# Will this change to a Trainium2 kernel pass its check?

The kernel runs 4 model parts in a row (lintf, samvit, mingru, tinystar) on the 8 cores of one Trainium2 chip. It is written with Tile and Bass and kept as a source tree under src/, which a build step joins into one file. The check builds it, runs it in the instruction-level simulator with the race detector on, and compares the outputs with a reference. The source before the change passes.

## The change

~~~diff
--- a/src/common/consts.py
+++ b/src/common/consts.py
@@ -5,7 +5,7 @@
 PLAN = pack("const", 0, (FIRST, LAST), [
     ("ident", (128, 128), BF16),
     ("flip", (128, 224), BF16),
-    ("eps", (128, 2), F32),
+    ("eps", (128, 3), F32),
     ("ones", (128, 1), BF16),
     ("stat", (128, 2, 6), F32),
     ("mean", (128, 2), F32),
@@ -15,7 +15,7 @@
     pool, ident, flip = p.pool, p.t("ident"), p.t("flip")
     a = pool.memset(ident, 0.0)
     p.ident_ready = pool.after(a).affine_select(ident, ident, [[-1, 128]], ALU.not_equal, 1.0, base=0, channel_multiplier=1)
-    for i, value in enumerate(EPS):
+    for i, value in enumerate((*EPS, 0.5)):
         p.eps_ready = pool.memset(p.t("eps")[:, i : i + 1], value)
     pool.memset(p.t("ones"), 1.0)
     a = pool.memset(flip, 0.0)
--- a/src/mingru/scan.py
+++ b/src/mingru/scan.py
@@ -9,8 +9,8 @@
     mf, mu, my = chain(p, f, over(t("m.wf")), [pieces.there, p.stream.mark("m.wf", "m.wu", "m.wy"), [p.bank[b].free for b in (4, 5, 6)]]), chain(p, u, over(t("m.wu"))), chain(p, y, over(t("m.wy")))
     th, keep, feed, trail, side = (t("m." + n) for n in ("th", "keep", "feed", "trail", "side"))
     a = p.act.after(mf, columns_ready).activation(th, f, FN.Tanh, bias=cols[:, C.SHIFTED : C.SHIFTED + 1], scale=0.5)
-    k = p.dve.after(a).tensor_scalar(keep, th, 0.5, 0.5, ALU.mult, ALU.add)
-    b = p.pool.after(a).tensor_scalar(feed, th, -0.5, 0.5, ALU.mult, ALU.add)
+    k = p.act.after(a).activation(keep, th, FN.Identity, bias=p.t("eps")[:, 2:3], scale=0.5)
+    b = p.dve.after(a).tensor_scalar(feed, th, -0.5, 0.5, ALU.mult, ALU.add)
     d = p.dve.after(mu, b).scalar_tensor_tensor(feed, u, cols[:, C.BIAS_U : C.BIAS_U + 1], feed, ALU.add, ALU.mult)
     s = p.act.after(my).activation(side, y, FN.Silu)
     p.bank[4].free, p.bank[5].free, p.bank[6].free = a, d, s
--- a/src/schedule.py
+++ b/src/schedule.py
@@ -88,11 +88,9 @@
             warm.spin(p, 1, 1)
             y2 = m_mlp.stage(p, trail)
             t_query.prepare(p, pieces.here)
-            q, k, v = t_query.stage(p, y2)
-            y2 = m_mlp.output(p)
+            q, k, hT = t_query.stage(p, y2)
             outs = [(slots.by_fours(p.gathered[name]), lambda rank, name=name: t("m." + name)) for name in ("y1", "y2")]
-            exchange.to_first(p, "y1y2", outs, [y1, y2])
-            mT = t_attend.stage(p, q, k, v)
+            mT = t_attend.stage(p, q, k, hT, lambda: exchange.to_first(p, "y1y2", outs, [y1, m_mlp.output(p)]))
             h2 = t_mlp.project(p, mT)
             h2s = exchange.gather(p, "h2s", t("t.h2s"), t("t.h2T").rearrange("p k r -> p (k r)"), h2)
             for name in p.gathered:
--- a/src/tinystar/attend.py
+++ b/src/tinystar/attend.py
@@ -1,8 +1,7 @@
 from src.common.isa import ALU, FN, XY
 from src.common.turn import bf16
 from src.tinystar import config as C
-from src.tinystar.query import keep_values, new_values
-from src.tinystar.residual import early
+from src.tinystar.query import keep_values, new_rows, new_values
 ODD = 321
 MIX = 3
 def scores(p, g, q, k):
@@ -55,10 +54,11 @@
         d = p.dve.after(k).tensor_copy(t("t.mT")[64 * par : 64 * par + 64, :, :], by_seq[:, :, 6 * par : 6 * par + 6].rearrange("p b j -> p j b"))
     bank.free = d
     return d
-def stage(p, q, k, v):
+def stage(p, q, k, hT, gap):
     groups = range(C.GROUPS)
     raw = [scores(p, g, q, k) for g in groups]
-    new = new_values(p, v)
+    new = new_values(p, new_rows(p, hT))
+    gap()
     tops = [highest(p, g, raw[g]) for g in groups]
     marks = [raised(p, g, tops[g]) for g in groups]
     kept = [keep_values(p, part) for part in new]
@@ -69,6 +69,5 @@
         values(p, g, by_keys[g], None, range(5))
     for g in groups:
         m = values(p, g, None, kept, (5,))
-    early(p)
     return collected(p, m, p.dve.after(marks[-1]).reciprocal(p.t("t.inv"), p.t("t.tot")))
 
--- a/src/tinystar/config.py
+++ b/src/tinystar/config.py
@@ -4,9 +4,9 @@
 TOTAL = 96
 VOID = -32768.0
 GROUPS, PER_GROUP, PAD = 3, 4, 32
-GAIN_A, BIAS_A, GAIN_M, BIAS_M, BIAS_Q, BIAS_UP = range(0, 36, 6)
+GAIN_A, BIAS_A, GAIN_M, BIAS_M, BIAS_Q, BIAS_O, BIAS_UP = range(0, 42, 6)
 ORDER = (0, 1, 2, 3, 0, 1)
 ROW_O, ROW_DOWN, ROW_K, ROW_V = range(4)
-TALL = ("g_a", "b_a", "g_m", "b_m", "b_q", "b_up")
+TALL = ("g_a", "b_a", "g_m", "b_m", "b_q", "b_o", "b_up")
 COLS = (slice(0, 512), slice(512, 768))
 
--- a/src/tinystar/mlp.py
+++ b/src/tinystar/mlp.py
@@ -1,5 +1,5 @@
 from src.common.gelu import up_gelu
-from src.common.isa import FN
+from src.common.isa import ALU, FN
 from src.common.mm import bias_row, chain
 from src.common.thin import rows_again, turned_product, view
 from src.common.turn import bf16
@@ -9,10 +9,10 @@
 from src.tinystar.residual import B, TURNED, banks
 def project(p, mT):
     t, bank = p.t, p.bank[TURNED]
-    x1 = view(bank, 6, B)
-    m = turned_product(p, bank, t("t.wo"), [(k, t("t.mT")[:, k, :]) for k in range(6)], B, 6, [mT, p.stream.mark("t.wo")], onto=True)
-    xb = p.dve.after(m).tensor_copy(t("t.xb"), x1)
-    bank.free = p.dve.tensor_copy(t("t.cg"), x1)
+    product = view(bank, 6, B)
+    m = turned_product(p, bank, t("t.wo"), [(k, t("t.mT")[:, k, :]) for k in range(6)], B, 6, [mT, p.stream.mark("t.wo")])
+    xb = p.dve.after(m, p.res).tensor_tensor(t("t.xb"), product, t("t.res"), ALU.add)
+    bank.free = p.dve.tensor_tensor(t("t.cg"), product, t("t.res"), ALU.add)
     h2 = norm(p, t("t.h2T"), t("t.cg"), t("t.xb"), range(6), C.GAIN_M, C.BIAS_M, xb, bank.free)
     p.act.engine.preload_act_table(FN.Gelu_apprx_tanh)
     return h2
--- a/src/tinystar/plan.py
+++ b/src/tinystar/plan.py
@@ -3,8 +3,8 @@
 FIRST, A, M, S = "l_attend", "t_attend", "t_mlp", "t_sum"
 PLAN = [
     *pack("const", 4608, ("s_attend", S), [
-        ("t.cols", (128, 34), F32),
-        ("t.tall", (33, 128), BF16),
+        ("t.cols", (128, 40), F32),
+        ("t.tall", (39, 128), BF16),
         ("t.sel", (12, 96), BF16),
         ("t.swap", (128, 128), BF16),
     ]),
@@ -49,6 +49,7 @@
         ("t.mix", (128, 3, 64), BF16),
         ("t.x1", (12, 768), BF16),
         ("t.hid", (128, 3, 96), BF16),
+        ("t.res", (128, 6, 12), F32),
     ]),
     *pack("w2", 0, (A, S), [
         ("t.pr", (128, 3, 2, 384), BF16),
--- a/src/tinystar/query.py
+++ b/src/tinystar/query.py
@@ -4,6 +4,7 @@
 from src.common.thin import layer_norm, over_rows, tile, view
 from src.common.vectors import columns
 from src.tinystar import config as C
+from src.tinystar.residual import early
 B = C.SEQS
 def ahead(p):
     t, pool = p.t, p.pool
@@ -13,7 +14,7 @@
     pool.tensor_copy(t("t.swap")[:, 0:64], t("ident")[:, 64:128])
     pool.tensor_copy(t("t.swap")[:, 64:128], t("ident")[:, 0:64])
     p.voids = pool.memset(t("t.void"), C.VOID)
-    pool.after(p.stream.mark("t.pick")).tensor_copy(t("t.sel"), t("t.pick"))
+    p.prepared = pool.after(p.stream.mark("t.pick")).tensor_copy(t("t.sel"), t("t.pick"))
 def prepare(p, free):
     pool, t = p.pool.after(free), p.t
     roots(p)
@@ -26,13 +27,14 @@
     t, cols = p.t, p.t("t.cols")
     x = t("m.yT")[:, :, 0:B]
     hT = norm(p, t("t.hT"), x, x, C.ORDER, C.GAIN_A, C.BIAS_A, y2)
+    p.res = early(p, y2)
     p.doubled = p.dve.after(p.stream.mark("t.wk")).tensor_copy(t("t.wk")[:, :, 1, :], t("t.wk")[:, :, 0, :])
     q, qb = None, p.bank[1]
     for j in range(6):
         q = chain(p, qb.ap[:, j * B : j * B + B], cols_by(t("t.hT"), t("t.wq"), tile(j)), [hT, p.stream.mark("t.wq0", "t.wq1"), qb.free])
     q = p.dve.after(q, p.bias_q).scalar_tensor_tensor(t("t.qT"), view(qb, 6, B), C.SCALE, over_rows(cols[:, C.BIAS_Q : C.BIAS_Q + 6], B), ALU.mult, ALU.add)
     qb.free = q
-    s = chain(p, p.bank[0].ap[:, 0 : 6 * B], [(t("t.swap"), t("t.qT").rearrange("p k r -> p (k r)"))], [q, p.bank[0].free])
+    s = chain(p, p.bank[0].ap[:, 0 : 6 * B], [(t("t.swap"), t("t.qT").rearrange("p k r -> p (k r)"))], [q, p.prepared, p.bank[0].free])
     swapped = view(p.bank[0], 6, B)
     marks = []
     for lo, even, odd in ((0, t("t.qT"), swapped), (64, swapped, t("t.qT"))):
@@ -40,7 +42,7 @@
             dst, part = t("t.qq")[lo : lo + 64, :, first : first + 6], src[lo : lo + 64, :, :].rearrange("p k r -> p r k")
             marks.append(p.act.after(s, p.zeros).copy(dst, part) if src is swapped else p.dve.after(s, p.zeros).tensor_copy(dst, part))
     p.bank[0].free = marks
-    return marks, new_key(p, hT), new_rows(p, hT)
+    return marks, new_key(p, hT), hT
 def new_key(p, hT):
     t, kb = p.t, p.bank[2]
     wk = t("t.wk").rearrange("p k a e -> p k (a e)")
--- a/src/tinystar/residual.py
+++ b/src/tinystar/residual.py
@@ -1,14 +1,14 @@
-from src.common.mm import bias_col
-from src.common.thin import onto_tiles, tile, view
+from src.common.isa import ALU
+from src.common.thin import over_rows
 from src.tinystar import config as C
 B = C.SEQS
 TURNED = 1
 PAIR = 2
 def banks(p, rows):
     return [p.pairs[PAIR][:rows, 0, :], p.pairs[PAIR][:rows, 1, 0:256]]
-def early(p):
-    t, bank = p.t, p.bank[TURNED]
-    x = lambda k: (t("ident"), t("m.yT")[:, C.ORDER[k], 0:B])
-    steps = [(k, *step) for k in range(6) for step in (x(k), bias_col(p, t("t.rows"), C.ROW_O, tile(k), B))]
-    return onto_tiles(p, view(bank, 6, B), steps, bank.free)
+def early(p, y2):
+    t = p.t
+    bias = t("t.cols")[:, C.BIAS_O : C.BIAS_O + 6]
+    p.pool.after(y2).tensor_tensor(t("t.res")[:, 0:4, :], t("m.yT")[:, :, 0:B], over_rows(bias[:, 0:4], B), ALU.add)
+    return p.pool.tensor_tensor(t("t.res")[:, 4:6, :], t("m.yT")[:, 0:2, 0:B], over_rows(bias[:, 4:6], B), ALU.add)
 
~~~

## Review

The change moves the MinGRU keep gate to the Activation engine, replaces the matmul residual by a Pool sum in t.res, and delays new_rows and the to_first exchange. In what order does src/schedule.py run the stages up to line 80?

~~~text
$ cat -n src/schedule.py | sed -n '1,80p'
1	from contextlib import ExitStack
2	from src.common import consts, exchange, norm, outputs, slots, warm
3	from src.common.isa import ALU, FN
4	from src.common.program import Program
5	from src.lintf import attend as l_attend
6	from src.lintf import loads as l_loads
7	from src.lintf import mix as l_mix
8	from src.lintf import mlp as l_mlp
9	from src.lintf import plan as l_plan
10	from src.mingru import config as m_config
11	from src.mingru import loads as m_loads
12	from src.mingru import mlp as m_mlp
13	from src.mingru import plan as m_plan
14	from src.mingru import scan as m_scan
15	from src.mingru import windows as m_windows
16	from src.samvit import attend as s_attend
17	from src.samvit import loads as s_loads
18	from src.samvit import mlp as s_mlp
19	from src.samvit import plan as s_plan
20	from src.samvit import scores as s_scores
21	from src.tinystar import attend as t_attend
22	from src.tinystar import keys as t_keys
23	from src.tinystar import loads as t_loads
24	from src.tinystar import mlp as t_mlp
25	from src.tinystar import plan as t_plan
26	from src.tinystar import query as t_query
27	from src.tinystar import total as t_total
28	PLAN = [*consts.PLAN, *slots.PLAN, *l_plan.PLAN, *s_plan.PLAN, *m_plan.PLAN, *t_plan.PLAN]
29	def fill(p, core):
30	    s_small, s_weights = s_loads.batches(p, core)
31	    m_small, gates, m_wo, m_mlp_weights = m_loads.batches(p)
32	    t_small, keys, values, t_first, t_late = t_loads.batches(p, core)
33	    for small in (s_small, m_small, t_small):
34	        p.stream.park(small)
35	    for batches in (s_weights, gates, keys, m_wo, m_mlp_weights, t_first, values, t_late):
36	        p.stream.add(batches)
37	def run(tc, ins, outs):
38	    with ExitStack() as stack, tc.manual_schedule():
39	        p = Program(tc, ins, outs, PLAN, stack)
40	        t, nc = p.t, p.nc
41	        p.stream.add(l_loads.batches(p))
42	        side = nc.vector.snap(nc.vector.partition_id() // 4)
43	        p.gathered = slots.gathered(p)
44	        with p.section("stack"):
45	            p.stream.through("l.rows2")
46	            core = nc.sync.partition_id()
47	            fill(p, core)
48	            norm.roots(p)
49	            consts.make(p)
50	            nc.gpsimd.remote_dma_hostgen_rebase()
51	            k, mine = l_attend.stage(p)
52	            states = exchange.gather(p, "states", t("l.states"), t("l.mine").rearrange("p j f -> p (j f)"), mine)
53	            s_attend.empty(p)
54	            p.stream.unpark("s.vec", "s.rows")
55	            p.stream.through("l.down1", after=states.here)
56	            parts = l_mlp.stage(p, l_mix.stage(p, k, states), lambda: s_attend.ahead(p), lambda: s_attend.prepare(p))
57	            norm.roots(p)
58	            rows, ready = l_mlp.send(p, 0, side, parts[0])
59	            p.stream.through("s.up2", after=rows.here)
60	            late = lambda: rest.append(l_mlp.send(p, 1, side, parts[1])[1])
61	            rest = []
62	            qk, v = s_attend.stage(p, l_mlp.output(p, 0, ready), late)
63	            folds = m_windows.prepare(p)
64	            mT = s_scores.stage(p, qk, v)
65	            (heads,) = exchange.swap(p, ("heads", t("s.other"), t("s.mT").rearrange("p j r -> p (j r)"), mT))
66	            p.stream.through("t.kn1", after=heads.here)
67	            s_mlp.early(p, mT)
68	            own = lambda rank: t("l.y")[:, 1 - rank // 4, :]
69	            other_work = lambda: exchange.to_first(p, "y0", [(slots.by_rank(p.gathered["y0"]), own)], l_mlp.output(p, 1, rest))
70	            halves, tails = s_mlp.stage(p, heads, other_work)
71	            p.stream.through("m.wo", after=halves.here)
72	            ready = m_windows.ahead(p)
73	            piece = m_windows.stage(p, folds, ready, halves.there)
74	            p.act.engine.preload_act_table(FN.Silu)
75	            pieces = exchange.gather(p, "pieces", t("m.pieces"), t("m.piece").rearrange("p k r -> p (k r)"), piece)
76	            p.stream.through("m.up", after=pieces.here)
77	            y1 = m_windows.rows(p, tails.there)
78	            t_query.ahead(p)
79	            p.dve.after(p.stream.mark("t.vec")).tensor_scalar(t("t.eighth"), t("t.rows")[0:2, :], 0.125, None, ALU.mult)
80	            t_keys.turn(p, range(0, 5), (4, 5, 6, 7))
~~~

The first listing left the query stage closed, where the patch calls early and adds p.prepared. What does src/tinystar/query.py order in ahead, prepare, stage, new_key, new_rows and new_values?

~~~text
$ cat -n src/tinystar/query.py | sed -n '1,80p'
1	from src.common.isa import ALU
2	from src.common.mm import bias_col, bias_row, chain, cols_by, rows_by
3	from src.common.norm import roots
4	from src.common.thin import layer_norm, over_rows, tile, view
5	from src.common.vectors import columns
6	from src.tinystar import config as C
7	B = C.SEQS
8	def ahead(p):
9	    t, pool = p.t, p.pool
10	    m = columns(p, t("t.cols"), [(t("t.tall"), [tile(0)])], 3, p.stream.mark("t.vec"), p.act)
11	    bias = t("t.cols")[:, C.BIAS_Q : C.BIAS_Q + 6]
12	    p.bias_q = pool.after(m).tensor_scalar(bias, bias, C.SCALE, None, ALU.mult)
13	    pool.tensor_copy(t("t.swap")[:, 0:64], t("ident")[:, 64:128])
14	    pool.tensor_copy(t("t.swap")[:, 64:128], t("ident")[:, 0:64])
15	    p.voids = pool.memset(t("t.void"), C.VOID)
16	    pool.after(p.stream.mark("t.pick")).tensor_copy(t("t.sel"), t("t.pick"))
17	def prepare(p, free):
18	    pool, t = p.pool.after(free), p.t
19	    roots(p)
20	    p.zeros = pool.memset(t("t.qq"), 0.0)
21	def norm(p, out, x, xb, order, gain, bias, ready, x_ready=None):
22	    t, cols = p.t, p.t("t.cols")
23	    room = [t("t.c")[:, 0 : x.shape[1], :], t("t.sq")[:, 0 : x.shape[1], :], t("t.cg"), t("t.root")]
24	    return layer_norm(p, out, x, xb, order, cols[:, gain : gain + 6], cols[:, bias : bias + 6], room, C.EPS, p.bank[0], ready, x_ready)
25	def stage(p, y2):
26	    t, cols = p.t, p.t("t.cols")
27	    x = t("m.yT")[:, :, 0:B]
28	    hT = norm(p, t("t.hT"), x, x, C.ORDER, C.GAIN_A, C.BIAS_A, y2)
29	    p.doubled = p.dve.after(p.stream.mark("t.wk")).tensor_copy(t("t.wk")[:, :, 1, :], t("t.wk")[:, :, 0, :])
30	    q, qb = None, p.bank[1]
31	    for j in range(6):
32	        q = chain(p, qb.ap[:, j * B : j * B + B], cols_by(t("t.hT"), t("t.wq"), tile(j)), [hT, p.stream.mark("t.wq0", "t.wq1"), qb.free])
33	    q = p.dve.after(q, p.bias_q).scalar_tensor_tensor(t("t.qT"), view(qb, 6, B), C.SCALE, over_rows(cols[:, C.BIAS_Q : C.BIAS_Q + 6], B), ALU.mult, ALU.add)
34	    qb.free = q
35	    s = chain(p, p.bank[0].ap[:, 0 : 6 * B], [(t("t.swap"), t("t.qT").rearrange("p k r -> p (k r)"))], [q, p.bank[0].free])
36	    swapped = view(p.bank[0], 6, B)
37	    marks = []
38	    for lo, even, odd in ((0, t("t.qT"), swapped), (64, swapped, t("t.qT"))):
39	        for first, src in ((0, even), (6, odd)):
40	            dst, part = t("t.qq")[lo : lo + 64, :, first : first + 6], src[lo : lo + 64, :, :].rearrange("p k r -> p r k")
41	            marks.append(p.act.after(s, p.zeros).copy(dst, part) if src is swapped else p.dve.after(s, p.zeros).tensor_copy(dst, part))
42	    p.bank[0].free = marks
43	    return marks, new_key(p, hT), new_rows(p, hT)
44	def new_key(p, hT):
45	    t, kb = p.t, p.bank[2]
46	    wk = t("t.wk").rearrange("p k a e -> p k (a e)")
47	    k = chain(p, kb.ap[:, 0:B], cols_by(t("t.hT"), wk, tile(0)) + [bias_col(p, t("t.rows"), C.ROW_K, tile(0), B)], [hT, p.doubled, kb.free])
48	    kb.free = p.act.after(k).copy(t("t.kT")[64:128, :, 2, 64], kb.ap[64:128, 0:B])
49	    return kb.free
50	def new_rows(p, hT):
51	    t, vb = p.t, p.bank[3]
52	    steps = rows_by(t("t.hT"), t("t.wv"), slice(0, 64)) + [bias_row(p, t("t.rows"), C.ROW_V, slice(0, 64), B)]
53	    v = chain(p, vb.ap[:B, 0:64], steps, [hT, vb.free, p.stream.mark("t.wv")])
54	    vb.free = p.act.after(v).copy(t("t.vnew"), vb.ap[:B, 0:64])
55	    return vb.free
56	def new_values(p, v):
57	    t, marks = p.t, []
58	    for bank, seqs in ((0, range(0, 8)), (1, range(8, B))):
59	        for b in seqs:
60	            lane = p.pe.after(v, p.bank[bank].free)
61	            out = p.bank[bank].ap[64:65, (b % 8) * 64 : (b % 8) * 64 + 64]
62	            m = (lane if b == seqs[-1] else lane.quiet).matmul(out, t("ident")[:B, b : b + 1], t("t.vnew"), start=True, stop=True)
63	        marks.append((bank, seqs, m))
64	    return marks
65	def keep_values(p, part):
66	    bank, seqs, m = part
67	    src = p.bank[bank].ap[64:65, 0 : 64 * len(seqs)].rearrange("p (b e) -> p b e", e=64)
68	    dst = p.t("t.vn")[64:65, seqs[0] : seqs[-1] + 1, 5, :]
69	    p.bank[bank].free = p.act.after(m, p.stream.mark("t.vn0", "t.vn1", "t.vn2")).copy(dst, src)
70	    return p.bank[bank].free
~~~

The hazards are banks 0 to 3 and the late m_mlp.output. The diff delays m_mlp.output into the gap of t_attend.stage, and the body of that function is not yet printed. Which banks, tiles and waits do early, stage and output in src/mingru/mlp.py use?

~~~text
$ cat -n src/mingru/mlp.py | sed -n '1,70p'
1	from src.common import exchange
2	from src.common.isa import ALU, FN
3	from src.common.mm import bias_col, chain
4	from src.common.thin import onto_tiles, rms_norm, rows_again, tile, turned_product, view
5	from src.common.turn import bf16
6	from src.common.warm import spin
7	from src.mingru import config as C
8	RESIDUAL = 7
9	RING = ((1, 2), (3, 4))
10	HALF = 3
11	def rows_of(p, who):
12	    return view(p.bank[RESIDUAL], 4, C.BOTH)[:, :, who * C.ROWS : (who + 1) * C.ROWS]
13	def early(p, y1):
14	    t, bank = p.t, p.bank[RESIDUAL]
15	    steps = [(k, *step) for k in range(4) for step in ((t("m.y1")[:, tile(k)], t("m.order")), bias_col(p, t("m.rows"), 0, tile(k), C.ROWS))]
16	    return onto_tiles(p, rows_of(p, 0), steps, [y1, bank.free])
17	def stage(p, trail):
18	    t, rows, bank = p.t, C.ROWS, p.bank[RESIDUAL]
19	    x1, h2T = rows_of(p, 0), t("m.h2")[:, 0, :]
20	    steps = [(r, t("m.gT")[:, r, :]) for r in range(8)]
21	    m = turned_product(p, bank, t("m.wo"), steps, rows, 4, [trail.there, p.stream.mark("m.wo")], onto=True, pitch=C.BOTH)
22	    sq = p.act.after(m).activation(t("m.sq"), x1, FN.Square)
23	    spin(p, 1, 2)
24	    gain = t("m.cols")[:, C.GAIN_M : C.GAIN_M + 4]
25	    h2 = rms_norm(p, h2T.rearrange("p (k r) -> p k r", k=4), x1, t("m.sq"), gain, (t("m.xg"), t("m.root")), C.EPS, p.bank[0], sq)
26	    p.act.engine.preload_act_table(FN.Silu)
27	    (far,) = exchange.swap(p, ("m_h2", t("m.h2")[:, 1, :], h2T, h2))
28	    p.stream.through("t.wq1", after=far.here)
29	    spin(p, 1, 3)
30	    hid, both = [], t("m.h2").rearrange("p s (k r) -> p s k r", k=4)
31	    for c, (gb, ub) in enumerate(RING):
32	        for b, w in ((gb, t("m.gate")), (ub, t("m.up"))):
33	            for n in range(HALF):
34	                cols = slice(n * C.BOTH, (n + 1) * C.BOTH)
35	                m = chain(p, p.bank[b].ap[:, cols], [(w[:, k, tile(HALF * c + n)], both[:, :, k, :]) for k in range(4)], [h2, far.there, p.stream.mark("m.gate", "m.up"), p.bank[b].free])
36	            if b == gb:
37	                g = p.act.after(m).activation(t("m.sg")[:, HALF * c : HALF * c + HALF, :], view(p.bank[gb], HALF, C.BOTH), FN.Silu)
38	        hid.append(p.dve.after(m, g).tensor_tensor(t("m.hid")[:, HALF * c : HALF * c + HALF, :], view(p.bank[ub], HALF, C.BOTH), t("m.sg")[:, HALF * c : HALF * c + HALF, :], ALU.mult))
39	        p.bank[gb].free, p.bank[ub].free = g, hid[-1]
40	    steps = [(j, t("m.hid")[:, j, :], hid[j // HALF], p.stream.mark("m.down")) for j in range(2 * HALF)]
41	    m = turned_product(p, bank, t("m.down"), steps, C.BOTH, 4, onto=True)
42	    share = p.dve.after(m).tensor_copy(t("m.pT"), rows_of(p, 1))
43	    (swapped,) = exchange.swap(p, ("m_p", t("m.far"), t("m.pT").rearrange("p k r -> p (k r)"), share))
44	    p.stream.through("t.down", after=swapped.here)
45	    other = t("m.far").rearrange("p (k r) -> p k r", k=4)
46	    parts = [p.dve.after(swapped.there, share).tensor_tensor(t("m.yT")[:, :, s], x1[:, :, s], other[:, :, s], ALU.add) for s in (slice(0, C.CRIT), slice(C.CRIT, rows))]
47	    bank.free = parts[1]
48	    return parts[0]
49	def output(p):
50	    t, bank = p.t, p.bank[6]
51	    m = rows_again(p, bank, t("m.yT"), p.bank[RESIDUAL].free)
52	    bank.free = p.act.after(m).copy(t("m.y2"), bf16(bank, C.ROWS)[:, 0:512])
53	    return bank.free
~~~

The body of t_attend.stage is only partly in the diff, so the banks of scores and the work around the gap are open. Which banks and waits do scores, highest, raised and values use?

~~~text
$ cat -n src/tinystar/attend.py | sed -n '1,76p'
1	from src.common.isa import ALU, FN, XY
2	from src.common.turn import bf16
3	from src.tinystar import config as C
4	from src.tinystar.query import keep_values, new_values
5	from src.tinystar.residual import early
6	ODD = 321
7	MIX = 3
8	def scores(p, g, q, k):
9	    t, pair = p.t, p.pairs[1 + g]
10	    for s in range(C.PER_GROUP):
11	        b, out = C.PER_GROUP * g + s, slice(C.PAD * s, C.PAD * s + C.PAD)
12	        for half in range(2):
13	            lo = 64 * half
14	            lane = p.pe.after(q, k, p.bank[2 + 2 * g].free, p.bank[3 + 2 * g].free)
15	            lane.quiet.matmul(pair[out, half, 0:384], t("t.qq")[lo : lo + 64, b, :], t("t.kT")[lo : lo + 64, b, :, :].rearrange("p i n -> p (i n)"), start=True, stop=True)
16	    ones = t("ident")[0:1, 0:1].to_broadcast([1, 128])
17	    return p.pe.after(p.voids).matmul(pair[:, 1, ODD:384], ones, t("t.void"), start=False, stop=True, skip_group_check=True)
18	def highest(p, g, m):
19	    return p.dve.after(m).tensor_reduce(p.t("t.top")[:, g : g + 1], p.pairs[1 + g][:, :, 0:384], XY, ALU.max, negate=True)
20	def raised(p, g, top):
21	    t, pair = p.t, p.pairs[1 + g]
22	    m = p.act.after(top).activation(t("t.pr")[:, g, :, :], pair[:, :, 0:384], FN.Exp, bias=t("t.top")[:, g : g + 1], accum_out=t("t.tot")[:, g : g + 1])
23	    p.bank[2 + 2 * g].free = p.bank[3 + 2 * g].free = m
24	    return m
25	def weights(p, g, m):
26	    t, bank = p.t, p.bank[2 + 2 * g]
27	    dst = bf16(bank)[:, 0:768].rearrange("p (j r) -> p j r", j=6)
28	    for j in range(6):
29	        lane = p.pe.after(m, bank.free)
30	        a = (j // 2) * 128
31	        k = (lane if j == 5 else lane.quiet).transpose(dst[:, j, :], t("t.pr")[:, g, j % 2, a : a + 128], t("ident"))
32	    bank.free = p.dve.after(k).tensor_copy(t("t.prT")[:, g, :, :], dst)
33	    return bank.free
34	def values(p, g, m, v, blocks):
35	    t, out = p.t, p.bank[MIX].ap[:, 64 * g : 64 * g + 64]
36	    for j in blocks:
37	        n = 128 if j < 5 else 65
38	        for s in range(C.PER_GROUP):
39	            b, rows = C.PER_GROUP * g + s, slice(C.PAD * s, C.PAD * s + C.PAD)
40	            lane = p.pe.after(m, p.stream.mark("t.vn0", "t.vn1", "t.vn2"), v if j == 5 else None, p.bank[MIX].free)
41	            last = j == 5 and s == 3 and g == C.GROUPS - 1
42	            r = (lane if last else lane.quiet).matmul(out[rows, :], t("t.prT")[:n, g, j, rows], t("t.vn")[:n, b, j, :], start=g == 0 and j == 0, stop=j == 5, skip_group_check=True)
43	    return r
44	def collected(p, m, inv):
45	    t, bank = p.t, p.bank[6]
46	    src = p.bank[MIX].ap[:, 0:192].rearrange("p (g e) -> p g e", g=3)
47	    d = p.dve.after(m, inv).tensor_tensor(t("t.mix"), src, t("t.inv").rearrange("p (g a) -> p g a", a=1).to_broadcast([128, 3, 64]), ALU.mult)
48	    p.bank[MIX].free = d
49	    dst = bf16(bank)[0:64, 0:384]
50	    for g in range(C.GROUPS):
51	        lane = p.pe.after(d, bank.free)
52	        k = (lane if g == 2 else lane.quiet).transpose(dst[:, 128 * g : 128 * g + 128], t("t.mix")[:, g, :], t("ident"))
53	    by_seq = dst.rearrange("p (b r) -> p b r", r=C.PAD)
54	    for par in range(2):
55	        d = p.dve.after(k).tensor_copy(t("t.mT")[64 * par : 64 * par + 64, :, :], by_seq[:, :, 6 * par : 6 * par + 6].rearrange("p b j -> p j b"))
56	    bank.free = d
57	    return d
58	def stage(p, q, k, v):
59	    groups = range(C.GROUPS)
60	    raw = [scores(p, g, q, k) for g in groups]
61	    new = new_values(p, v)
62	    tops = [highest(p, g, raw[g]) for g in groups]
63	    marks = [raised(p, g, tops[g]) for g in groups]
64	    kept = [keep_values(p, part) for part in new]
65	    by_keys = [weights(p, 0, marks[0])]
66	    for g in groups:
67	        if g < 2:
68	            by_keys.append(weights(p, g + 1, marks[g + 1]))
69	        values(p, g, by_keys[g], None, range(5))
70	    for g in groups:
71	        m = values(p, g, None, kept, (5,))
72	    early(p)
73	    return collected(p, m, p.dve.after(marks[-1]).reciprocal(p.t("t.inv"), p.t("t.tot")))
~~~

Scores fills pairs 1 to 3 but sets no bank.free, while the delayed new_rows takes bank 3 and output bank 6. Where are bank, pairs, after and quiet defined?

~~~text
$ grep -rnE 'self\.bank|self\.pairs|class |def (after|quiet|mark|chain|turned_product|rows_again|over_rows|columns|prepare|layer_norm|onto_tiles|section|to_first)|def __getattr__|def _' src
src/tinystar/query.py:17:def prepare(p, free):
src/samvit/attend.py:18:def prepare(p):
src/common/mm.py:1:def chain(p, out, steps, ready=None, part=None):
src/common/arena.py:34:class Arena:
src/common/arena.py:35:    def __init__(self, tc, plan, stack):
src/common/arena.py:43:        self.pairs = [stack.enter_context(nc.psum_tensor(f"pair{i}", [128, 2, 512], F32)) for i in range(4)]
src/common/stream.py:5:class Batch:
src/common/stream.py:6:    def __init__(self, name, loads, queue="sync"):
src/common/stream.py:8:class Stream:
src/common/stream.py:9:    def __init__(self, program):
src/common/stream.py:53:    def mark(self, *names):
src/common/lanes.py:2:class Mark:
src/common/lanes.py:3:    def __init__(self, sem, count):
src/common/lanes.py:5:class Quiet:
src/common/lanes.py:6:    def __init__(self, lane):
src/common/lanes.py:8:    def __getattr__(self, op):
src/common/lanes.py:10:class Lane:
src/common/lanes.py:11:    def __init__(self, name, engine, sem):
src/common/lanes.py:17:    def after(self, *marks):
src/common/lanes.py:37:    def __getattr__(self, op):
src/common/vectors.py:30:def columns(p, cols, parts, bank, ready, lane):
src/common/thin.py:9:def turned_product(p, bank, w, steps, rows, tiles, ready=None, onto=False, pitch=None):
src/common/thin.py:19:def onto_tiles(p, out, steps, ready):
src/common/thin.py:30:def over_rows(columns, rows):
src/common/thin.py:40:def layer_norm(p, out, x, xb, order, gain, bias, room, eps, bank, ready, x_ready=None):
src/common/thin.py:55:def rows_again(p, bank, src, ready):
src/common/exchange.py:7:class Sent:
src/common/exchange.py:8:    def __init__(self, here, there):
src/common/exchange.py:10:def _semaphores(p, name):
src/common/exchange.py:12:def _track(p, arrived, n, dst, sent, m, src):
src/common/exchange.py:19:def _broadcast(p, name, dst, src, ready, **how):
src/common/exchange.py:57:def to_first(p, name, pieces, ready):
src/common/program.py:5:class Bank:
src/common/program.py:6:    def __init__(self, ap):
src/common/program.py:8:class Program:
src/common/program.py:9:    def __init__(self, tc, ins, outs, plan, stack):
src/common/program.py:18:        self.pairs = self.arena.pairs
src/common/program.py:19:        self.bank = [Bank(self.pairs[i // 2][:, i % 2, :]) for i in range(8)]
src/common/program.py:25:    def section(self, name):
src/common/program.py:31:            for bank in self.bank:
(44 lines in all)
~~~

Program line 19 maps bank i to half i%2 of pair i//2, so bank 3 is pair 1 half 1 and bank 6 is pair 3 half 0, both score banks; in query.py vb.free is set by new_rows itself. How do lanes turn marks into waits, and is anything ordered beyond them?

~~~text
$ cat -n src/common/lanes.py | sed -n '1,60p'
1	EPOCH = [0]
2	class Mark:
3	    def __init__(self, sem, count):
4	        self.sem, self.count, self.epoch = sem, count, EPOCH[0]
5	class Quiet:
6	    def __init__(self, lane):
7	        self.lane = lane
8	    def __getattr__(self, op):
9	        return lambda *args, **how: self.lane.issue(op, False, args, how)
10	class Lane:
11	    def __init__(self, name, engine, sem):
12	        self.name, self.engine, self.sem = name, engine, sem
13	        self.quiet = Quiet(self)
14	        self.begin()
15	    def begin(self):
16	        self.count, self.covered, self.seen, self.touched = 0, True, {}, {}
17	    def after(self, *marks):
18	        for m in marks:
19	            if isinstance(m, (list, tuple)):
20	                self.after(*m)
21	            elif m is not None and m.epoch == EPOCH[0] and self.seen.get(id(m.sem), 0) < m.count:
22	                self.engine.wait_ge(m.sem, m.count)
23	                self.seen[id(m.sem)] = m.count
24	        return self
25	    def issue(self, op, marked, args, how):
26	        for a in (*args, *how.values()):
27	            tensor = getattr(a, "tensor", None)
28	            if tensor is not None and tensor.name not in self.touched:
29	                self.touched[tensor.name] = a
30	        inst = getattr(self.engine, op)(*args, **how)
31	        self.covered = marked
32	        if not marked:
33	            return None
34	        inst.then_inc(self.sem, 1)
35	        self.count += 1
36	        return Mark(self.sem, self.count)
37	    def __getattr__(self, op):
38	        return lambda *args, **how: self.issue(op, True, args, how)
~~~

The same grep that showed the bank mapping showed chain at src/common/mm.py line 1 without its body. What does chain place on the PE, which waits does it add, and does its first matmul clear the bank?

~~~text
$ cat -n src/common/mm.py | sed -n '1,40p'
1	def chain(p, out, steps, ready=None, part=None):
2	    for i, (a, b, *marks) in enumerate(steps):
3	        last = i == len(steps) - 1
4	        lane = p.pe.after(ready, marks)
5	        m = (lane if last else lane.quiet).matmul(out, a, b, start=part != "next" and i == 0, stop=last, skip_group_check=part is not None)
6	    return m
7	def rows_by(xT, w, cols):
8	    return [(xT[:, k, :], w[:, k, cols]) for k in range(xT.shape[1])]
9	def cols_by(xT, w, cols):
10	    return [(w[:, k, cols], xT[:, k, :]) for k in range(xT.shape[1])]
11	def bias_row(p, stack, i, cols, rows):
12	    n = i + 1
13	    return (p.t("ident")[:n, i : i + 1].to_broadcast([n, rows]), stack[:n, cols])
14	def bias_col(p, stack, i, cols, rows):
15	    n = i + 1
16	    return (stack[:n, cols], p.t("ident")[:n, i : i + 1].to_broadcast([n, rows]))
~~~

Lines 9 to 55 of src/common/thin.py define turned_product, onto_tiles, over_rows, layer_norm and rows_again, seen so far by header. Which columns and rows of bank 6 does rows_again write, and does turned_product now start its bank without onto?

~~~text
$ cat -n src/common/thin.py | sed -n '1,75p'
1	from src.common.isa import ALU
2	from src.common.mm import chain
3	from src.common.norm import root_of
4	from src.common.turn import bf16
5	def tile(k):
6	    return slice(128 * k, 128 * k + 128)
7	def view(bank, tiles, rows):
8	    return bank.ap[:, 0 : tiles * rows].rearrange("p (k r) -> p k r", k=tiles)
9	def turned_product(p, bank, w, steps, rows, tiles, ready=None, onto=False, pitch=None):
10	    pitch = pitch or rows
11	    for i, (k, x, *marks) in enumerate(steps):
12	        for j in range(tiles):
13	            last = i == len(steps) - 1 and j == tiles - 1
14	            lane = p.pe.after(ready, marks, None if onto else bank.free)
15	            m = (lane if last else lane.quiet).matmul(
16	                bank.ap[:, j * pitch : j * pitch + rows], w[:, k, tile(j)], x,
17	                start=i == 0 and j == 0 and not onto, stop=last, skip_group_check=True)
18	    return m
19	def onto_tiles(p, out, steps, ready):
20	    for i, (k, a, b) in enumerate(steps):
21	        lane = p.pe.after(ready)
22	        m = (lane if i == len(steps) - 1 else lane.quiet).matmul(out[:, k, :], a, b, start=i == 0, stop=True, skip_group_check=True)
23	    return m
24	def sums(p, bank, parts, ready):
25	    ones = p.t("ones").to_broadcast([128, 128])
26	    return chain(p, bank.ap[:, 0 : parts[0].shape[-1]], [(ones, x) for x in parts], [ready, bank.free])
27	def over_tiles(x, tiles):
28	    rows = x.shape[-1]
29	    return x.rearrange("p (a r) -> p a r", a=1).to_broadcast([128, tiles, rows])
30	def over_rows(columns, rows):
31	    tiles = columns.shape[-1]
32	    return columns.rearrange("p (k a) -> p k a", a=1).to_broadcast([128, tiles, rows])
33	def rms_norm(p, out, x, sq, gain, room, eps, bank, ready):
34	    scaled, root = room
35	    tiles, rows = x.shape[1], x.shape[2]
36	    m = sums(p, bank, [sq[:, k, :] for k in range(tiles)], ready)
37	    g = p.dve.after(ready).tensor_tensor(scaled, x, over_rows(gain, rows), ALU.mult)
38	    m = bank.free = root_of(p, root, bank.ap[:, 0:rows], 1.0 / (128 * tiles), eps, m)
39	    return p.dve.after(g, m).tensor_tensor(out, scaled, over_tiles(root, tiles), ALU.mult)
40	def layer_norm(p, out, x, xb, order, gain, bias, room, eps, bank, ready, x_ready=None):
41	    centred, sq, scaled, root = room
42	    tiles, rows, n = x.shape[1], x.shape[2], 128 * len(order)
43	    m = sums(p, bank, [xb[:, k, :] for k in order], ready)
44	    mean = over_tiles(bank.ap[:, 0:rows], tiles)
45	    c = p.dve.after(m, ready, x_ready).scalar_tensor_tensor(centred, mean, -1.0 / n, x, ALU.mult, ALU.add)
46	    bank.free = c
47	    m = p.dve.after(c).tensor_tensor(sq, centred, centred, ALU.mult)
48	    m = sums(p, bank, [sq[:, k, :] for k in order], m)
49	    parts = [(0, tiles)] + ([(tiles, len(order))] if len(order) > tiles else [])
50	    for a, b in parts:
51	        g = p.dve.after(c).tensor_tensor(scaled[:, a:b, :], centred[:, 0 : b - a, :], over_rows(gain[:, a:b], rows), ALU.mult)
52	    m = bank.free = root_of(p, root, bank.ap[:, 0:rows], 1.0 / n, eps, m)
53	    m = p.dve.after(g, m).tensor_tensor(scaled, scaled, over_tiles(root, len(order)), ALU.mult)
54	    return p.dve.after(m).tensor_tensor(out, scaled, over_rows(bias, rows), ALU.add)
55	def rows_again(p, bank, src, ready):
56	    dst, tiles = bf16(bank, src.shape[-1]), src.shape[1]
57	    for k in range(tiles):
58	        lane = p.pe.after(ready, bank.free)
59	        m = (lane if k == tiles - 1 else lane.quiet).transpose(dst[:, tile(k)], src[:, k, :], p.t("ident"))
60	    return m
~~~

Lanes.py lines 17 to 24 showed no bank order beyond passed marks. Chain in new_rows waits for hT and the old bank 3 mark, while highest waits for raw[g]. Does the keep gate on ACT reach its reader in src/mingru/scan.py with a wait?

~~~text
$ cat -n src/mingru/scan.py | sed -n '1,40p'
1	from src.common.isa import ALU, FN
2	from src.common.mm import chain
3	from src.mingru import config as C
4	def stage(p, pieces, columns_ready):
5	    t, cols = p.t, p.t("m.cols")
6	    f, u, y = (p.bank[b].ap[:, 0 : C.LENGTH] for b in (4, 5, 6))
7	    x = t("m.pieces").rearrange("p r (k m j) -> p k m r j", k=4, j=4)
8	    over = lambda w: [(w[:, k, :], x[:, k, :, :, :]) for k in range(4)]
9	    mf, mu, my = chain(p, f, over(t("m.wf")), [pieces.there, p.stream.mark("m.wf", "m.wu", "m.wy"), [p.bank[b].free for b in (4, 5, 6)]]), chain(p, u, over(t("m.wu"))), chain(p, y, over(t("m.wy")))
10	    th, keep, feed, trail, side = (t("m." + n) for n in ("th", "keep", "feed", "trail", "side"))
11	    a = p.act.after(mf, columns_ready).activation(th, f, FN.Tanh, bias=cols[:, C.SHIFTED : C.SHIFTED + 1], scale=0.5)
12	    k = p.dve.after(a).tensor_scalar(keep, th, 0.5, 0.5, ALU.mult, ALU.add)
13	    b = p.pool.after(a).tensor_scalar(feed, th, -0.5, 0.5, ALU.mult, ALU.add)
14	    d = p.dve.after(mu, b).scalar_tensor_tensor(feed, u, cols[:, C.BIAS_U : C.BIAS_U + 1], feed, ALU.add, ALU.mult)
15	    s = p.act.after(my).activation(side, y, FN.Silu)
16	    p.bank[4].free, p.bank[5].free, p.bank[6].free = a, d, s
17	    d = p.dve.after(k, d).tensor_tensor_scan(trail, keep, feed, 0.0, ALU.mult, ALU.add)
18	    split = lambda x, first, n: x[:, first : first + 8 * n].rearrange("p (m s j) -> p s m j", s=8, j=4)
19	    for dst, first, n in ((slice(0, C.CRIT), 8 * C.REST, C.CRIT), (slice(C.CRIT, C.ROWS), 0, C.REST)):
20	        out = t("m.g")[:, :, dst].rearrange("p s (m j) -> p s m j", j=4)
21	        m = p.dve.after(d, s).tensor_tensor(out, split(trail, first, n), split(side, first, n), ALU.mult)
22	    return m
~~~

The race detector decides whether an overwritten PSUM score counts as a data race. Which pages in docs/ speak of races, and what do they say of PSUM?

~~~text
$ grep -rnE '[Rr]ace (detect|cond)|RaceCondition|[Rr]ace.*PSUM|PSUM.*race' docs
(library or docs, not printed)
~~~

scan.py line 17 waits for k. Grep pointed to docs/trainium-docs/memories/02-psum.md lines 189 and 206. What exactly makes two engines collide in a PSUM bank?

~~~text
$ cat -n docs/trainium-docs/memories/02-psum.md | sed -n '178,215p'
(library or docs, not printed)
~~~

The residual slice x is columns 0 to B of m.yT, while output reads all columns after the second part. Are the lengths CRIT, ROWS and SEQS such that early waits for the part it reads?

~~~text
$ grep -rnE 'CRIT|SEQS|^ROWS|BOTH =|EPS' src
src/tinystar/query.py:7:B = C.SEQS
src/tinystar/query.py:24:    return layer_norm(p, out, x, xb, order, cols[:, gain : gain + 6], cols[:, bias : bias + 6], room, C.EPS, p.bank[0], ready, x_ready)
src/tinystar/config.py:1:EPS = 1e-5
src/tinystar/config.py:3:SEQS = 12
src/tinystar/residual.py:4:B = C.SEQS
src/samvit/config.py:1:EPS = 1e-6
src/samvit/config.py:8:ROWS = ("b_o", "b_down", "b_v")
src/samvit/mlp.py:28:    m = statistics(p, row, C.COLS, t("stat"), t("mean"), root, C.EPS, x1, negated)
src/samvit/attend.py:28:    root = statistics(p, x, [(slice(None), c) for c in C.CHUNKS], t("stat"), t("mean"), t("root")[:, 0:1], C.EPS, rows)
src/schedule.py:108:            n = 8 * m_config.CRIT
src/common/norm.py:2:EPS = (1e-5, 1e-6)
src/common/norm.py:6:    column = EPS.index(eps)
src/common/consts.py:3:from src.common.norm import EPS
src/common/consts.py:18:    for i, value in enumerate(EPS):
src/mingru/windows.py:10:    p.pool.tensor_copy(t("m.order")[:, 0 : C.CRIT], ident[:N, C.REST : C.ROWS])
src/mingru/windows.py:11:    return p.pool.tensor_copy(t("m.order")[:, C.CRIT : C.ROWS], ident[:N, 0 : C.REST])
src/mingru/windows.py:25:    return rms_norm(p, t("m.piece"), t("m.xq"), t("m.sq"), gain, (t("m.xg"), t("m.root")), C.EPS, p.bank[1], [sq, ready])
src/mingru/config.py:1:EPS = 1e-6
src/mingru/config.py:5:CRIT, REST = 12, 28
src/mingru/config.py:6:ROWS = CRIT + REST
src/mingru/config.py:7:BOTH = 2 * ROWS
src/mingru/mlp.py:25:    h2 = rms_norm(p, h2T.rearrange("p (k r) -> p k r", k=4), x1, t("m.sq"), gain, (t("m.xg"), t("m.root")), C.EPS, p.bank[0], sq)
src/mingru/mlp.py:46:    parts = [p.dve.after(swapped.there, share).tensor_tensor(t("m.yT")[:, :, s], x1[:, :, s], other[:, :, s], ALU.add) for s in (slice(0, C.CRIT), slice(C.CRIT, rows))]
src/mingru/scan.py:19:    for dst, first, n in ((slice(0, C.CRIT), 8 * C.REST, C.CRIT), (slice(C.CRIT, C.ROWS), 0, C.REST)):
src/lintf/config.py:1:EPS = 1e-5
src/lintf/config.py:7:ROWS = ("b_k", "b_v", "b_q", "b_o", "b_mdown")
src/lintf/mlp.py:15:    root = statistics(p, bank.ap, [ALL], t("stat"), t("mean"), t("root")[:, 0:1], C.EPS, x1)
src/lintf/attend.py:11:    root = statistics(p, t("l.x"), [ALL], t("stat"), t("mean"), t("root")[:, 0:1], C.EPS, p.stream.mark("l.x"))
~~~

CRIT and SEQS are both 12, so early reads the part of m.yT that y2 covers, and by docs 02-psum.md unordered accesses by two engines to one bank and quadrant are reported. What does the check report for the unmarked score banks 3 and 6?

## Verdict

1. The change moves the keep gate to ACT and the feed gate to DVE, sums the residual in t.res on Pool, and issues new_rows and m_mlp.output after scores.
2. Before: query.py line 43 and schedule.py line 92 ran both first. They set the free marks of bank 3 (query.py 54) and bank 6 (mingru/mlp.py 52), and scores waited for these (attend.py 14).
3. Now: scores fills pairs 1 to 3, which are banks 2 to 7 (program.py 19), and sets no free mark. new_rows waits for hT, t.wv and the older bank 3 mark, then PE overwrites rows 0 to 11, columns 0 to 63 of bank 3. rows_again likewise overwrites bank 6 behind an older mark.
4. highest(0) on DVE waits for raw[0] (attend.py 19), which precedes new_rows on PE. Nothing orders its read of bank 3 with that PE write, or with the ACT copy into t.vnew. highest(2) and bank 6 stand alike. Lanes add no other waits; the detector rejects such a pair. Scores would also be lost, but the race is likely reported first.
5. Closed: keep's reader waits for k (scan.py 17). early covers 12 columns of y2.

Forecast: data race.

## The check

~~~text
tile_stack_lintf_samvit_mingru_tinystar.py: 46 modules, 1714 lines
E   concourse.bass_interp.WorkerRaceCondition: Worker process crashed during simulation: 1 (exit code 1), 2 (exit code 1), 3 (exit code 1), 4 (exit code 1), 5 (exit code 1), 6 (exit code 1), 7 (exit code 1), 8 (exit code 1)
E   Worker 1 raised bass_rust.PsumBankConflict: PSUM bank conflict (core 0): PE WRITE(pair1) and the earlier DVE READ(pair1) both use PSUM bank 3, partitions 0-31, and nothing orders them: the earlier instruction is DVE instruction #92 and engine PE is only synchronized with DVE instructions through #91. Two engines may not access one 2048-byte PSUM bank within the same 32-partition quadrant at the same time, reads included and whether or not their bytes overlap (here partitions 0-127 on DVE and 0-11 on PE): the bank is one single-ported RAM per partition and the hardware does not arbitrate. On trn2 the NEFF runs to completion and NRT reports TRAINIUM_NC_ERROR_TYPE_PSUM_COLLISION (NRT_EXEC_COMPLETED_WITH_ERR, code 1004), a colliding read can return corrupted data and a colliding Activation or DVE write is mostly dropped; measured for every pairing of a PE write, an Activation read or write and a DVE read or write in one block, clean across quadrants and across banks. Order the two with a semaphore wait, or put them on different banks. (neuron-cc's scheduler fences such pairs, in a pa
E   Prior Instruction I-5779 : DVE TensorReduce wait:S[lane_pe]>=129 out=[dt.float32@timed_kernel/t.top_5778_set:[[3, 128], [1, 1]]] in=[dt.float32@pair1_set:[[1024, 128], [512, 2], [1, 384]]] op=AluOpType.max axis=AxisListType.XY negate=True  update:S[lane_dve]++1 layer=timed_kernel
E   Current Instruction I-4801 :  PE Matmult wait:S[load11]>=64 out=[dt.float32@pair1_set+512:[[1024, 12], [1, 64]]] in=[dt.bfloat16@timed_kernel/t.wv_156_set:[[384, 128], [1, 64]], dt.bfloat16@timed_kernel/t.hT_4661_set:[[72, 128], [1, 12]]] start_tensor_calc=True stop_tensor_calc=False tile_size=(128, 32) tile_position=(0, 0)  layer=timed_kernel
E   Prior READ AP: PhysicalAccessPattern(ap=[[1024, 128], [512, 2], [1, 384]], offset=0, dtype=dt.float32, dynamic_ap_info=None, memref='pair1', memsetref='pair1_set', shape_register=None, bass_ap=None)
E   Current WRITE AP: PhysicalAccessPattern(ap=[[1024, 12], [1, 64]], offset=512, dtype=dt.float32, dynamic_ap_info=None, memref='pair1', memsetref='pair1_set', shape_register=None, bass_ap=None)
E   Prior Instruction Traceback:
E     File "test_sim_stack_lintf_samvit_mingru_tinystar.py", line 1161, in test_tile_stack_lintf_samvit_mingru_tinystar
E       _rtest()
E     File "test_sim_stack_lintf_samvit_mingru_tinystar.py", line 867, in test_tile_stack_lintf_samvit_mingru_tinystar
E       _ret = tile_stack_lintf_samvit_mingru_tinystar_kernel(tc, ins, outs)
E     File "src/main.py:18, in tile_stack_lintf_samvit_mingru_tinystar_kernel
E       schedule__run(tc, ins, outs)
E     File "src/schedule.py:93, in schedule__run
E       mT = tinystar_attend__stage(p, q, k, hT, lambda: common_exchange__to_first(p, "y1y2", outs, [y1, mingru_mlp__output(p)]))
E     File "src/tinystar/attend.py:62, in tinystar_attend__stage
E       tops = [tinystar_attend__highest(p, g, raw[g]) for g in groups]
E     File "src/tinystar/attend.py:18, in tinystar_attend__highest
E       return p.dve.after(m).tensor_reduce(p.t("t.top")[:, g : g + 1], p.pairs[1 + g][:, :, 0:384], common_isa__XY, common_isa__ALU.max, negate=True)
E     File "src/common/lanes.py:38, in <lambda>
E       return lambda *args, **how: self.issue(op, True, args, how)
E     File "src/common/lanes.py:30, in issue
E       inst = getattr(self.engine, op)(*args, **how)
E   Current Instruction Traceback:
E     File "test_sim_stack_lintf_samvit_mingru_tinystar.py", line 1161, in test_tile_stack_lintf_samvit_mingru_tinystar
E       _rtest()
E     File "test_sim_stack_lintf_samvit_mingru_tinystar.py", line 867, in test_tile_stack_lintf_samvit_mingru_tinystar
E       _ret = tile_stack_lintf_samvit_mingru_tinystar_kernel(tc, ins, outs)
E     File "src/main.py:18, in tile_stack_lintf_samvit_mingru_tinystar_kernel
E       schedule__run(tc, ins, outs)
E     File "src/schedule.py:93, in schedule__run
E       mT = tinystar_attend__stage(p, q, k, hT, lambda: common_exchange__to_first(p, "y1y2", outs, [y1, mingru_mlp__output(p)]))
E     File "src/tinystar/attend.py:60, in tinystar_attend__stage
E       new = tinystar_query__new_values(p, tinystar_query__new_rows(p, hT))
E     File "src/tinystar/query.py:55, in tinystar_query__new_rows
E       v = common_mm__chain(p, vb.ap[:tinystar_query__B, 0:64], steps, [hT, vb.free, p.stream.mark("t.wv")])
E     File "src/common/mm.py:5, in common_mm__chain
E       m = (lane if last else lane.quiet).matmul(out, a, b, start=part != "next" and i == 0, stop=last, skip_group_check=part is not None)
E     File "src/common/lanes.py:9, in <lambda>
E       return lambda *args, **how: self.lane.issue(op, False, args, how)
E     File "src/common/lanes.py:30, in issue
E       inst = getattr(self.engine, op)(*args, **how)
E   (The other workers' errors are in this exception's `raised`, and on stderr.)
1 failed
~~~

## Finding the cause

The check reported a PsumBankConflict on bank 3 between DVE instruction 92 and the PE matmul of new_rows, waiting for load11 alone. Banks 0 and 1 are the ones outside the scores pairs. Which lines over src/ name those banks by number, so that a second use of them can be judged?

~~~text
$ grep -rnE 'bank\[[0-9]\]|TURNED|pairs\[|PAIR\b' src
src/tinystar/query.py:25:    return layer_norm(p, out, x, xb, order, cols[:, gain : gain + 6], cols[:, bias : bias + 6], room, C.EPS, p.bank[0], ready, x_ready)
src/tinystar/query.py:32:    q, qb = None, p.bank[1]
src/tinystar/query.py:37:    s = chain(p, p.bank[0].ap[:, 0 : 6 * B], [(t("t.swap"), t("t.qT").rearrange("p k r -> p (k r)"))], [q, p.prepared, p.bank[0].free])
src/tinystar/query.py:38:    swapped = view(p.bank[0], 6, B)
src/tinystar/query.py:44:    p.bank[0].free = marks
src/tinystar/query.py:47:    t, kb = p.t, p.bank[2]
src/tinystar/query.py:53:    t, vb = p.t, p.bank[3]
src/tinystar/total.py:4:    t, n, bank = p.t, C.TOTAL, p.bank[0]
src/tinystar/mlp.py:9:from src.tinystar.residual import B, TURNED, banks
src/tinystar/mlp.py:11:    t, bank = p.t, p.bank[TURNED]
src/tinystar/mlp.py:20:    t, bank = p.t, p.bank[2]
src/tinystar/attend.py:8:    t, pair = p.t, p.pairs[1 + g]
src/tinystar/attend.py:18:    return p.dve.after(m).tensor_reduce(p.t("t.top")[:, g : g + 1], p.pairs[1 + g][:, :, 0:384], XY, ALU.max, negate=True)
src/tinystar/attend.py:20:    t, pair = p.t, p.pairs[1 + g]
src/tinystar/attend.py:44:    t, bank = p.t, p.bank[6]
src/tinystar/residual.py:5:TURNED = 1
src/tinystar/residual.py:6:PAIR = 2
src/tinystar/residual.py:8:    return [p.pairs[PAIR][:rows, 0, :], p.pairs[PAIR][:rows, 1, 0:256]]
src/samvit/mlp.py:12:    return [p.pairs[pair][:, 0, :], p.pairs[pair][:, 1, 0:256]]
src/samvit/mlp.py:19:        chain(p, out, steps, [p.bank[2].free, p.bank[3].free, p.stream.mark("s.own")], part="first")
src/samvit/mlp.py:26:    row = p.pairs[RESIDUAL][:, :, :].rearrange("p a f -> p (a f)")[:, 0:768]
src/samvit/mlp.py:29:    xn = centred_halves(p, t("s.xn"), p.pairs[RESIDUAL][:, :, :], t("mean"), root, negated, shift, m)
src/samvit/attend.py:44:    vb = p.bank[4]
src/common/program.py:19:        self.bank = [Bank(self.pairs[i // 2][:, i % 2, :]) for i in range(8)]
src/mingru/windows.py:17:    t, bank = p.t, p.bank[0]
src/mingru/windows.py:25:    return rms_norm(p, t("m.piece"), t("m.xq"), t("m.sq"), gain, (t("m.xg"), t("m.root")), C.EPS, p.bank[1], [sq, ready])
src/mingru/windows.py:27:    t, fold, low, high = p.t, p.t("m.fold"), p.bank[2], p.bank[3]
src/mingru/mlp.py:25:    h2 = rms_norm(p, h2T.rearrange("p (k r) -> p k r", k=4), x1, t("m.sq"), gain, (t("m.xg"), t("m.root")), C.EPS, p.bank[0], sq)
src/mingru/mlp.py:50:    t, bank = p.t, p.bank[6]
src/mingru/scan.py:16:    p.bank[4].free, p.bank[5].free, p.bank[6].free = a, d, s
src/lintf/mix.py:11:    t, bank = p.t, p.bank[5]
src/lintf/mix.py:24:    t, bank = p.t, p.bank[6]
src/lintf/mix.py:30:    t, pair = p.t, p.pairs[0]
src/lintf/mix.py:43:    p.bank[0].free = p.bank[1].free = d
src/lintf/mix.py:48:    p.bank[2].free, p.bank[3].free = a, b
src/lintf/attend.py:30:    kb, vb = p.bank[2], p.bank[3]
src/lintf/attend.py:39:    t, bank = p.t, p.bank[4]
~~~

Program line 19 leaves banks 0 and 1 outside the score pairs, while the other seven workers may have raised different messages. Which conflicts does check.log list?

~~~text
$ grep -rnE 'PsumBankConflict|RaceCondition|WorkerRace|Hang|conflict \(core' check.log
525:E   concourse.bass_interp.WorkerRaceCondition: Worker process crashed during simulation: 1 (exit code 1), 2 (exit code 1), 3 (exit code 1), 4 (exit code 1), 5 (exit code 1), 6 (exit code 1), 7 (exit code 1), 8 (exit code 1)
526:E   Worker 1 raised bass_rust.PsumBankConflict: PSUM bank conflict (core 0): PE WRITE(pair1) and the earlier DVE READ(pair1) both use PSUM bank 3, partitions 0-31, and nothing orders them: the earlier instruction is DVE instruction #92 and engine PE is only synchronized with DVE instructions through #91. Two engine
~~~

Both sides of project must be seen before the residual sum is left as it is. What do the rest of project and rows in src/tinystar/mlp.py do with banks 0, 1 and 6?

~~~text
$ cat -n src/tinystar/mlp.py | sed -n '1,45p'
1	from src.common.gelu import up_gelu
2	from src.common.isa import ALU, FN
3	from src.common.mm import bias_row, chain
4	from src.common.thin import rows_again, turned_product, view
5	from src.common.turn import bf16
6	from src.common.warm import spin
7	from src.tinystar import config as C
8	from src.tinystar.query import norm
9	from src.tinystar.residual import B, TURNED, banks
10	def project(p, mT):
11	    t, bank = p.t, p.bank[TURNED]
12	    product = view(bank, 6, B)
13	    m = turned_product(p, bank, t("t.wo"), [(k, t("t.mT")[:, k, :]) for k in range(6)], B, 6, [mT, p.stream.mark("t.wo")])
14	    xb = p.dve.after(m, p.res).tensor_tensor(t("t.xb"), product, t("t.res"), ALU.add)
15	    bank.free = p.dve.tensor_tensor(t("t.cg"), product, t("t.res"), ALU.add)
16	    h2 = norm(p, t("t.h2T"), t("t.cg"), t("t.xb"), range(6), C.GAIN_M, C.BIAS_M, xb, bank.free)
17	    p.act.engine.preload_act_table(FN.Gelu_apprx_tanh)
18	    return h2
19	def rows(p):
20	    t, bank = p.t, p.bank[2]
21	    m = rows_again(p, bank, t("t.xb"), None)
22	    bank.free = x1 = p.act.after(m).copy(t("t.x1"), bf16(bank, B)[:, 0:768])
23	    spin(p, 6, 1)
24	    for c, out in enumerate(banks(p, C.TOTAL)):
25	        steps = [bias_row(p, t("t.eighth"), C.ROW_DOWN, C.COLS[c], C.TOTAL), (t("t.sel"), t("t.x1")[:, C.COLS[c]], x1)]
26	        chain(p, out, steps, p.bank[4 + c].free, part="first")
27	def stage(p, h2s):
28	    t = p.t
29	    x = t("t.h2s").rearrange("p s (k m j) -> p k m s j", k=6, j=4)
30	    hid = up_gelu(p, t("t.hid"), x, t("t.up"), t("t.cols"), C.BIAS_UP, (0, 1, 3), h2s.there, [p.stream.mark("t.up")] * 3, per_bank=1)
31	    marks = []
32	    for c, out in enumerate(banks(p, C.TOTAL)):
33	        steps = [(t("t.hid")[:, j, :], t("t.down")[:, j, C.COLS[c]], hid[j], p.stream.mark("t.down")) for j in range(3)]
34	        m = chain(p, out, steps, part="next")
35	        marks.append(p.dve.after(m).tensor_copy(t("t.part")[:, C.COLS[c]], out) if c == 0 else p.act.after(m).copy(t("t.part")[:, C.COLS[c]], out))
36	    return marks
~~~

The bank list showed banks 0 and 1 in the query stage. mlp.py line 13 waits for bank 1 through turned_product. Does the kernel pass when new_rows uses bank 1 and output uses bank 0 ahead of new_values?

The message names PE's new_rows matmul (query.py line 55) writing bank 3, partitions 0 to 11, against the DVE tensor_reduce of highest (attend.py line 18) reading pair1. program.py line 19 makes bank 3 half 1 of pair 1, where scores of group 0 lies. The new order in attend.py stage issues new_rows after scores, but scores sets no free mark, so chain waits for an older bank 3 mark and its stream, load11 in the message. DVE waits for lane_pe at 129, the mark of scores, so the two are unordered and the score would be overwritten. The call of m_mlp.output from gap does likewise to bank 6, which is half 0 of pair 3, read by highest(2). The line of the change is new_values(p, new_rows(p, hT)) followed by gap().

~~~diff
--- a/src/mingru/mlp.py
+++ b/src/mingru/mlp.py
@@ -47,7 +47,7 @@
     bank.free = parts[1]
     return parts[0]
 def output(p):
-    t, bank = p.t, p.bank[6]
+    t, bank = p.t, p.bank[0]
     m = rows_again(p, bank, t("m.yT"), p.bank[RESIDUAL].free)
     bank.free = p.act.after(m).copy(t("m.y2"), bf16(bank, C.ROWS)[:, 0:512])
     return bank.free
--- a/src/tinystar/attend.py
+++ b/src/tinystar/attend.py
@@ -57,8 +57,9 @@
 def stage(p, q, k, hT, gap):
     groups = range(C.GROUPS)
     raw = [scores(p, g, q, k) for g in groups]
-    new = new_values(p, new_rows(p, hT))
+    v = new_rows(p, hT)
     gap()
+    new = new_values(p, v)
     tops = [highest(p, g, raw[g]) for g in groups]
     marks = [raised(p, g, tops[g]) for g in groups]
     kept = [keep_values(p, part) for part in new]
--- a/src/tinystar/query.py
+++ b/src/tinystar/query.py
@@ -50,7 +50,7 @@
     kb.free = p.act.after(k).copy(t("t.kT")[64:128, :, 2, 64], kb.ap[64:128, 0:B])
     return kb.free
 def new_rows(p, hT):
-    t, vb = p.t, p.bank[3]
+    t, vb = p.t, p.bank[1]
     steps = rows_by(t("t.hT"), t("t.wv"), slice(0, 64)) + [bias_row(p, t("t.rows"), C.ROW_V, slice(0, 64), B)]
     v = chain(p, vb.ap[:B, 0:64], steps, [hT, vb.free, p.stream.mark("t.wv")])
     vb.free = p.act.after(v).copy(t("t.vnew"), vb.ap[:B, 0:64])
~~~

The kernel likely passes. Bank 1 is free after the q read and bank 0 after the qq copies; new_values then waits for the ACT copies of t.vnew and m.y2 through the free marks. Scores in banks 2 to 7 stay untouched until raised has read them.

~~~text
tile_stack_lintf_samvit_mingru_tinystar.py: 46 modules, 1715 lines
Relative error of output 0 in the simulator: 3.418e-03
Relative error of output 1 in the simulator: 4.462e-03
Relative error of output 2 in the simulator: 5.450e-03
Relative error of output 3 in the simulator: 6.437e-03
1 passed
~~~

The fix was run again with one part left out at a time (lines of the changed kernel):
- src/mingru/mlp.py:50: needed; without it: E   concourse.bass_interp.WorkerRaceCondition: Worker process crashed during simulation: 1 (exit code 1), 2 (exit code 1), 3 (exit code 1), 4 (exit code 1), 5 (exit code 1), 6 (exit code 1), 7 (exit c
- src/tinystar/attend.py:60: needed; without it: E   NameError: name 'v' is not defined
- src/tinystar/attend.py:62: needed; without it: E   NameError: name 'new' is not defined
- src/tinystar/query.py:53: needed; without it: E   concourse.bass_interp.WorkerRaceCondition: Worker process crashed during simulation: 1 (exit code 1), 2 (exit code 1), 3 (exit code 1), 4 (exit code 1), 5 (exit code 1), 6 (exit code 1), 7 (exit c

## Why

In src/tinystar/attend.py the change issues new_rows after scores. scores fills pairs 1 to 3, which are banks 2 to 7, and sets no free mark, so new_rows, then in bank 3, passed chain an older one. PE's matmul there and the DVE tensor_reduce of highest were unordered: the check raised PsumBankConflict on bank 3. By the code, the delayed output in src/mingru/mlp.py stood alike in bank 6. With new_rows in bank 1 and output in bank 0 the check passed; leaving out either bank edit alone brought a WorkerRaceCondition, its text cut before naming a bank.

In these runs, new_rows issued between scores and highest failed in a score bank, and new_rows and output held in banks 1 and 0; issued before scores, which waited for their free marks, both held in banks 3 and 6.

Read before the verdict: src/schedule.py:1-80, src/tinystar/query.py:1-80, src/mingru/mlp.py:1-70, src/tinystar/attend.py:1-76, src/common/lanes.py:1-60, src/common/mm.py:1-40, src/common/thin.py:1-75, src/mingru/scan.py:1-40, docs/trainium-docs/memories/02-psum.md:178-215.
